# Will this change to a Trainium2 kernel pass its check?

The kernel runs 3 model parts in a row (pe, gru, lumina) on the 8 cores of one Trainium2 chip. It is written with Tile and Bass and kept as a source tree under src/, which a build step joins into one file. The check builds it, runs it in the instruction-level simulator with the race detector on, and compares the outputs with a reference. The source before the change passes.

## The change

~~~diff
--- a/src/pe/attention.py
+++ b/src/pe/attention.py
@@ -66,7 +66,7 @@
 def begin(k, p):
     s = State()
     s.maxes = [call for job in JOBS for call in max_units(k, s, job)]
-    k.pe.after(k.dve, p.turns[1, 1].done)
+    k.pe.after(k.dve, p.turns[1, 0].done)
     k.pe.after(k.pool, p.blank)
     for which in range(2):
         k.pe.after(k.act, p.raw[2, which])
@@ -74,12 +74,16 @@
         s.maxes.pop(0)()
     return s
 def run(k, p, s):
-    k.pe.after(k.dve, p.values[len(CHUNKS) - 1])
+    k.pe.after(k.dve, p.turns[2, 1].done)
     tables.use(k, tables.ATTENTION)
     maxes = s.maxes
     units = [unit for job in JOBS for unit in units_of(job)]
     later = {}
-    for _ in range(9 - 4 + LEAD):
+    for _ in range(9 - 4):
+        maxes.pop(0)()
+    p.rest()
+    k.pe.after(k.dve, p.turns[1, 0].sin)
+    for _ in range(LEAD):
         maxes.pop(0)()
     for i in range(len(units) + 2 + LATER[-1]):
         if i < len(units):
@@ -88,6 +92,7 @@
             maxes.pop(0)()
         if 2 <= i < len(units) + 2:
             job, t, tiles = units[i - 2]
+            k.pe.after(k.dve, p.values[2] if t + tiles > 8 else None)
             value(k, s, job, t, tiles)
             if t + tiles == TILES:
                 later[i + LATER[0]] = lambda job=job: invert(k, s, job)
--- a/src/pe/first.py
+++ b/src/pe/first.py
@@ -34,8 +34,10 @@
             angles.add(k, [(sb.pe_angn[:, a, c[0] : c[0] + c[1]], by_block(out, c)) for a, out in enumerate((sb.pe_cosT, sb.pe_sinT))])
         i = ROTATE.get(t)
         if i is not None:
-            project.turn(k, p, i, CHUNKS[i], angles.copied)
-            project.values(k, p, i, CHUNKS[i], marks[i][2], bias)
+            project.turn(k, p, i, CHUNKS[i], angles.copied, 1)
+            if i < 2:
+                project.turn(k, p, i, CHUNKS[i], angles.copied, 0)
+                project.values(k, p, i, CHUNKS[i], marks[i][2], bias)
         i = PRODUCTS.get(t)
         if i is not None:
             marks[i] = project.products(k, p, i, CHUNKS[i], [(k.act, n.copied[t - 2]), (k.dve, scaled)])
@@ -45,5 +47,10 @@
         if t == 12:
             s = attention.begin(k, p)
     k.norms, p.last, p.angles = n, marks[2][2], angles.copied
+    def rest():
+        k.pe.after(k.act, k.act.n)
+        project.turn(k, p, 2, CHUNKS[2], angles.copied, 0, project.BANK_SPARE)
+        project.values(k, p, 2, CHUNKS[2], marks[2][2], bias)
+    p.rest = rest
     return p, s
 
--- a/src/pe/layer.py
+++ b/src/pe/layer.py
@@ -29,16 +29,14 @@
     for key, out, in_ in (*load.output_weights(k), *load.up_weights(k), *load.down_weights(k)[:4]):
         k.stream.push(key, out, in_)
     projected, s = first.run(k, loads)
-    k.sp.after(k.dve, projected.turns[2, 1].done)
-    load.own_rows(k, loads.own)
-    for key, out, in_ in load.down_weights(k)[4:]:
-        k.stream.push(key, out, in_, [(k.dve, k.norms.rows[TILES - 1])])
-    for key, out, in_ in lumina_load.mod_weights(k)[:1]:
-        k.stream.push(key, out, in_, [(k.pe, projected.last)])
     k.pe.after(k.act, projected.angles)
     k.cols = vectors.turn(k, loads.late, project.BANK_SPARE)
     silu = mod.condition(k, (k.pool, k.cols))
     attention.run(k, projected, s)
+    k.sp.after(k.dve, projected.turns[2, 0].done)
+    load.own_rows(k, loads.own)
+    for key, out, in_ in (*load.down_weights(k)[4:], *lumina_load.mod_weights(k)[:1]):
+        k.stream.push(key, out, in_)
     warm(k, attention.BANKS_SCORE[1], 12)
     mod_loads = lumina_load.mod_weights(k)
     k.x.arrived(k.sp, "mix2")
--- a/src/pe/project.py
+++ b/src/pe/project.py
@@ -34,41 +34,40 @@
     _, _, t0, n, _, _ = chunk
     for line, mark in ready:
         k.pe.after(line, mark)
-    marks = []
-    for which, bank in enumerate((BANK_Q, BANK_K)):
+    marks = {}
+    for which, bank in ((1, BANK_K), (0, BANK_Q)):
         ps = sb.bank(bank)[:, 0:n]
         k.pe.after(k.act, s.raw.get((i - 1, which)))
         for c in range(KC):
             inst = nc.tensor.matmul(ps, lhsT=sb.w_qkv[:, which, c], rhs=sb.pe_hT[:, c, t0 : t0 + n], start=(c == 0), stop=(c == KC - 1))
-        marks.append(k.pe.mark(inst))
+        marks[which] = k.pe.mark(inst)
     ps = sb.bank(BANK_V)[:, 0:n]
     k.pe.after(k.dve, s.values.get(i - 1))
     for t in range(n // P):
         for c in range(KC):
             at = t0 + t * P
             inst = nc.tensor.matmul(ps[:, t * P : (t + 1) * P], lhsT=sb.pe_hT[:, c, at : at + P], rhs=sb.w_qkv[:, 2, c], start=(c == 0), stop=(c == KC - 1))
-    marks.append(k.pe.mark(inst))
+    marks[2] = k.pe.mark(inst)
     return marks
 def raw(k, s, i, n, marks):
-    for which, bank in enumerate((BANK_Q, BANK_K)):
+    for which, bank in ((1, BANK_K), (0, BANK_Q)):
         k.act.after(k.pe, marks[which])
         before = s.turns.get((i - 1, which))
         k.act.after(k.dve, before.sin if before else None)
         s.raw[i, which] = k.act.mark(
             k.nc.scalar.activation(out=k.sb.pe_qb[:, which, 0:n], in_=k.sb.bank(bank)[:, 0:n], func=ACT.Identity, bias=k.sb.v_cqk[:, which : which + 1], scale=1.0)
         )
-def turn(k, s, i, chunk, tables):
+def turn(k, s, i, chunk, tables, which, bank=None):
     sb = k.sb
     _, _, t0, n, _, _ = chunk
-    cols = slice(t0, t0 + n)
+    cols, dst = slice(t0, t0 + n), (sb.pe_qa, sb.pe_ka)[which]
     k.dve.after(k.act, tables)
-    for which, dst in enumerate((sb.pe_qa, sb.pe_ka)):
-        outs = [(slice(0, 64), dst[0:64, 0, cols]), (slice(64, 128), dst[0:64, 1, cols])]
-        before = s.turns.get((i - 1, which))
-        s.turns[i, which] = rope.rotate(
-            k, sb.pe_qb[:, which, 0:n], (k.act, s.raw[i, which]), n, sb.pe_cosT[:, cols], sb.pe_sinT[:, cols], BANKS_TURN[which],
-            (k.dve, before.sin if before else None), sb.pe_t1[:, which, 0:n], sb.pe_t2[:, which, 0:n], outs,
-        )
+    outs = [(slice(0, 64), dst[0:64, 0, cols]), (slice(64, 128), dst[0:64, 1, cols])]
+    before = s.turns.get((i - 1, which))
+    s.turns[i, which] = rope.rotate(
+        k, sb.pe_qb[:, which, 0:n], (k.act, s.raw[i, which]), n, sb.pe_cosT[:, cols], sb.pe_sinT[:, cols], BANKS_TURN[which] if bank is None else bank,
+        (k.dve, before.sin if before else None), sb.pe_t1[:, which, 0:n], sb.pe_t2[:, which, 0:n], outs,
+    )
 def values(k, s, i, chunk, mark, bias):
     nc, sb = k.nc, k.sb
     _, _, t0, n, _, _ = chunk
~~~

## Review

The change splits the rotation of queries and keys in src/pe/project.py and moves the last query turn into attention.run. What does src/pe/attention.py wait on before the move?

~~~text
$ cat -n src/pe/attention.py | sed -n '1,80p'
1	from src.common import banks, softmax, tables
2	from src.common.names import AXIS, P
3	from src.pe.config import CHUNKS, SCALE, TILES
4	PIECES = ((0, 640), (640, 640))
5	BANKS_MAX, BANKS_SCORE, BANKS_OUT = banks.of("max")[::2], banks.of("score"), banks.of("out")
6	JOBS = [(j, h) for j in range(len(CHUNKS)) for h in range(2)]
7	LEAD = 1
8	LATER = (1, 3)
9	class State:
10	    def __init__(self):
11	        self.max_ring, self.score_ring = softmax.Pass(BANKS_MAX), softmax.Pass(BANKS_SCORE)
12	        self.rows, self.scored, self.weighed, self.inverse, self.divided = {}, {}, {}, {}, {}
13	def max_units(k, s, job):
14	    sb, nc = k.sb, k.nc
15	    j, h = job
16	    _, _, t0, n, _, _ = CHUNKS[j]
17	    tiles = n // P
18	    def unit(t, i):
19	        k0, width = PIECES[i]
20	        softmax.max_unit(k, s.max_ring, sb.pe_qa[:, h, t0 + t * P : t0 + (t + 1) * P], sb.pe_ka[:, h], k0, width, sb.pe_m2[:, h, t, i : i + 1])
21	    def finish():
22	        m = sb.pe_m1[:, h, 0:tiles]
23	        k.dve.after(*s.max_ring.read[s.max_ring.count - 1])
24	        mark = k.dve.mark(nc.vector.reduce_max(out=m, in_=sb.pe_m2[:, h, 0:tiles], axis=AXIS.X))
25	        s.rows[job] = softmax.max_rows(k, m, mark, tiles, s.max_ring, sb.pe_qa[64:65, h, t0 : t0 + n])
26	    return [lambda t=t, i=i: unit(t, i) for i in range(2) for t in range(tiles)] + [finish]
27	def units_of(job):
28	    tiles = 512 // CHUNKS[job[0]][3]
29	    return [(job, t, tiles) for t in range(0, TILES, tiles)]
30	def score(k, s, job, t, tiles):
31	    sb, (j, h) = k.sb, job
32	    _, _, t0, n, _, _ = CHUNKS[j]
33	    probs = (sb.pe_PT0, sb.pe_PT1)[h]
34	    if t == 0:
35	        k.pe.after(k.dve, s.rows[job])
36	    free = (k.pe, s.weighed.get((j - 1, h, t + tiles - 1)))
37	    keys = [sb.pe_ka[:, h, u * P : (u + 1) * P] for u in range(t, t + tiles)]
38	    s.scored[job, t] = softmax.score_unit(k, s.score_ring, sb.pe_qa[:, h, t0 : t0 + n], keys, n, SCALE, probs[:, t : t + tiles, 0:n], free)
39	def value(k, s, job, t, tiles):
40	    sb, (j, h) = k.sb, job
41	    n = CHUNKS[j][3]
42	    probs = (sb.pe_PT0, sb.pe_PT1)[h]
43	    if t == 0:
44	        k.pe.after(k.dve, s.divided.get((j - 1, h)))
45	    for u in range(t, t + tiles):
46	        s.weighed[j, h, u] = softmax.value_unit(k, sb.bank(BANKS_OUT[h])[:, 0:n], sb.pe_va[:, u, h * P : h * P + P], probs[:, u, 0:n], s.scored[job, t], u == 0, u == TILES - 1)
47	def invert(k, s, job):
48	    sb, (j, h) = k.sb, job
49	    n = CHUNKS[j][3]
50	    mine, sums = softmax.halves(h == 1)
51	    k.act.after(k.pe, s.weighed[j, h, TILES - 1])
52	    k.act.after(k.dve, s.divided.get((j - 1, h)))
53	    k.act.chain(softmax.log(k, sb.pe_ln[mine, 0:n], sb.bank(BANKS_OUT[h])[sums, 0:n]))
54	    s.inverse[job] = k.act.mark(softmax.inverse(k, sb.pe_rl[mine, 0:n], sb.pe_ln[mine, 0:n]))
55	def divide(k, s, job):
56	    sb, (j, h) = k.sb, job
57	    _, _, _, n, each, own = CHUNKS[j]
58	    mine = softmax.halves(h == 1)[0]
59	    src = sb.bank(BANKS_OUT[h])[mine, 0:n].rearrange("p (c w) -> p c w", w=each)
60	    rec = sb.pe_rl[mine, 0:n].rearrange("p (c w) -> p c w", w=each)
61	    k.dve.after(k.act, s.inverse[job])
62	    s.divided[job] = k.dve.mark(k.nc.vector.tensor_mul(sb.pe_mix[mine, :, own : own + each], src, rec))
63	    if h == 1:
64	        k.pool.after(k.dve, s.divided[job])
65	        k.x.scatter(f"mix{j}", sb.pe_mixall[:, :, own : own + each], sb.pe_mix[:, :, own : own + each])
66	def begin(k, p):
67	    s = State()
68	    s.maxes = [call for job in JOBS for call in max_units(k, s, job)]
69	    k.pe.after(k.dve, p.turns[1, 1].done)
70	    k.pe.after(k.pool, p.blank)
71	    for which in range(2):
72	        k.pe.after(k.act, p.raw[2, which])
73	    for _ in range(4):
74	        s.maxes.pop(0)()
75	    return s
76	def run(k, p, s):
77	    k.pe.after(k.dve, p.values[len(CHUNKS) - 1])
78	    tables.use(k, tables.ATTENTION)
79	    maxes = s.maxes
80	    units = [unit for job in JOBS for unit in units_of(job)]
~~~

A maximum unit takes one tile of pe_qa and one key piece of pe_ka, 0 to 640 or 640 to 1280; begin runs four before any wait on the last turn. How does run interleave the remaining units?

~~~text
$ cat -n src/pe/attention.py | sed -n '76,125p'
76	def run(k, p, s):
77	    k.pe.after(k.dve, p.values[len(CHUNKS) - 1])
78	    tables.use(k, tables.ATTENTION)
79	    maxes = s.maxes
80	    units = [unit for job in JOBS for unit in units_of(job)]
81	    later = {}
82	    for _ in range(9 - 4 + LEAD):
83	        maxes.pop(0)()
84	    for i in range(len(units) + 2 + LATER[-1]):
85	        if i < len(units):
86	            score(k, s, *units[i])
87	        if maxes:
88	            maxes.pop(0)()
89	        if 2 <= i < len(units) + 2:
90	            job, t, tiles = units[i - 2]
91	            value(k, s, job, t, tiles)
92	            if t + tiles == TILES:
93	                later[i + LATER[0]] = lambda job=job: invert(k, s, job)
94	                later[i + LATER[1]] = lambda job=job: divide(k, s, job)
95	        if i in later:
96	            later[i]()
97	    return s
~~~

run scores unit i before a maximum unit, and values unit i two steps behind. What do the products, raw, turn and values in src/pe/project.py wait on, and which banks do they name?

~~~text
$ cat -n src/pe/project.py | sed -n '1,80p'
1	from src.common import banks, rope
2	from src.common.names import ACT, ALU, P
3	from src.pe.config import CHUNKS, KC
4	BANK_Q, BANK_K, BANKS_TURN, BANK_V, BANK_SPARE = (banks.of(n) for n in ("q", "k", "pair", "v", "spare"))
5	def fold(k, weights, early):
6	    nc, sb = k.nc, k.sb
7	    weights.done(k.pe)
8	    early.done(k.pe)
9	    ps, pv = sb.bank(BANK_Q), sb.bank(BANK_K)[:, 0:P]
10	    for i in range(2):
11	        for c in range(KC):
12	            nc.tensor.matmul(ps[:, i : i + 1], lhsT=sb.w_qkv[:, i, c], rhs=sb.v_ba[:, c : c + 1], start=(c == 0), stop=False)
13	        inst = nc.tensor.matmul(ps[:, i : i + 1], lhsT=sb.v_bqkv[:, i], rhs=sb.k_ones[0:1, 0:1], start=False, stop=True)
14	    qk = k.pe.mark(inst)
15	    for c in range(KC):
16	        nc.tensor.matmul(pv, lhsT=sb.v_ba[:, c : c + 1].broadcast_to([P, P]), rhs=sb.w_qkv[:, 2, c], start=(c == 0), stop=False)
17	    v = k.pe.mark(nc.tensor.matmul(pv, lhsT=sb.k_ones[0:1, :], rhs=sb.v_bqkv[:, 2], start=False, stop=True))
18	    early.done(k.dve)
19	    gains = k.dve.mark(nc.vector.tensor_copy(sb.v_gaf[:, :], sb.v_ga[:, :]))
20	    k.dve.after(k.pe, qk)
21	    nc.vector.tensor_copy(sb.v_cqk[:, :], ps[:, 0:2])
22	    k.act.after(k.pe, v)
23	    bias = k.act.mark(nc.scalar.copy(sb.pe_cvb[:, :], pv))
24	    k.dve.after(k.pe, v)
25	    k.dve.after(k.dve, gains)
26	    for c in range(KC):
27	        inst = nc.vector.tensor_scalar_mul(sb.w_qkv[:, :, c], sb.w_qkv[:, :, c], sb.v_gaf[:, c : c + 1])
28	    return k.dve.mark(inst), bias
29	class Chunks:
30	    def __init__(self):
31	        self.raw, self.turns, self.values = {}, {}, {}
32	def products(k, s, i, chunk, ready):
33	    nc, sb = k.nc, k.sb
34	    _, _, t0, n, _, _ = chunk
35	    for line, mark in ready:
36	        k.pe.after(line, mark)
37	    marks = []
38	    for which, bank in enumerate((BANK_Q, BANK_K)):
39	        ps = sb.bank(bank)[:, 0:n]
40	        k.pe.after(k.act, s.raw.get((i - 1, which)))
41	        for c in range(KC):
42	            inst = nc.tensor.matmul(ps, lhsT=sb.w_qkv[:, which, c], rhs=sb.pe_hT[:, c, t0 : t0 + n], start=(c == 0), stop=(c == KC - 1))
43	        marks.append(k.pe.mark(inst))
44	    ps = sb.bank(BANK_V)[:, 0:n]
45	    k.pe.after(k.dve, s.values.get(i - 1))
46	    for t in range(n // P):
47	        for c in range(KC):
48	            at = t0 + t * P
49	            inst = nc.tensor.matmul(ps[:, t * P : (t + 1) * P], lhsT=sb.pe_hT[:, c, at : at + P], rhs=sb.w_qkv[:, 2, c], start=(c == 0), stop=(c == KC - 1))
50	    marks.append(k.pe.mark(inst))
51	    return marks
52	def raw(k, s, i, n, marks):
53	    for which, bank in enumerate((BANK_Q, BANK_K)):
54	        k.act.after(k.pe, marks[which])
55	        before = s.turns.get((i - 1, which))
56	        k.act.after(k.dve, before.sin if before else None)
57	        s.raw[i, which] = k.act.mark(
58	            k.nc.scalar.activation(out=k.sb.pe_qb[:, which, 0:n], in_=k.sb.bank(bank)[:, 0:n], func=ACT.Identity, bias=k.sb.v_cqk[:, which : which + 1], scale=1.0)
59	        )
60	def turn(k, s, i, chunk, tables):
61	    sb = k.sb
62	    _, _, t0, n, _, _ = chunk
63	    cols = slice(t0, t0 + n)
64	    k.dve.after(k.act, tables)
65	    for which, dst in enumerate((sb.pe_qa, sb.pe_ka)):
66	        outs = [(slice(0, 64), dst[0:64, 0, cols]), (slice(64, 128), dst[0:64, 1, cols])]
67	        before = s.turns.get((i - 1, which))
68	        s.turns[i, which] = rope.rotate(
69	            k, sb.pe_qb[:, which, 0:n], (k.act, s.raw[i, which]), n, sb.pe_cosT[:, cols], sb.pe_sinT[:, cols], BANKS_TURN[which],
70	            (k.dve, before.sin if before else None), sb.pe_t1[:, which, 0:n], sb.pe_t2[:, which, 0:n], outs,
71	        )
72	def values(k, s, i, chunk, mark, bias):
73	    nc, sb = k.nc, k.sb
74	    _, _, t0, n, _, _ = chunk
75	    ps = sb.bank(BANK_V)[:, 0:n].rearrange("p (t f) -> p t f", f=P)
76	    a, tiles = t0 // P, n // P
77	    k.dve.after(k.pe, mark)
78	    k.dve.after(k.act, bias)
79	    for h, at in ((0, 0), (1, 192)):
80	        add = sb.pe_cvb[:, 64 * h : 64 * h + 64].unsqueeze(1).broadcast_to([P, tiles, 64])
~~~

products wait on raw of the previous chunk per bank and on values for BANK_V; raw waits on the previous rotation's sin; turn passes that sin as the wait. What does src/common/rope.py do with its bank and wait, and which engines does rotate use?

~~~text
$ cat -n src/common/rope.py | sed -n '1,80p'
1	from src.common.names import ALU, P
2	class Tables:
3	    def __init__(self, wide, bank):
4	        self.wide, self.bank, self.turned, self.copied = wide, bank, 0, 0
5	    def add(self, k, jobs):
6	        nc, sb = k.nc, k.sb
7	        k.pool.after(k.pe, self.turned)
8	        for i, (angles, _) in enumerate(jobs):
9	            n = angles.shape[1]
10	            for h in range(2):
11	                src = angles.unsqueeze(3).broadcast_to([P, n, 32, 2])
12	                spread = k.pool.mark(nc.gpsimd.tensor_copy(self.wide[:, 4 * i : 4 * i + n, h], src))
13	        k.pe.after(k.pool, spread)
14	        k.pe.after(k.act, self.copied)
15	        ps = sb.bank_bf(self.bank)
16	        for i, (angles, _) in enumerate(jobs):
17	            for t in range(angles.shape[1]):
18	                src = self.wide[:, 4 * i + t].rearrange("p h i two -> p (h i two)")
19	                inst = nc.tensor.transpose(ps[:, (4 * i + t) * P : (4 * i + t + 1) * P], src, sb.k_ident[:, :])
20	        self.turned = k.pe.mark(inst)
21	        k.act.after(k.pe, self.turned)
22	        for i, (angles, out) in enumerate(jobs):
23	            cols = ps[:, 4 * i * P : (4 * i + angles.shape[1]) * P]
24	            self.copied = k.act.mark(nc.scalar.copy(out, cols.rearrange("p (t c b) -> p t c b", c=8, b=16)))
25	class Turn:
26	    turned = sin = done = None
27	def rotate(k, raw, raw_mark, n, cos, sin, bank, bank_free, t1, t2, outs):
28	    nc, sb, r = k.nc, k.sb, Turn()
29	    ps = sb.bank(bank)[:, 0:n]
30	    k.pe.after(*raw_mark)
31	    k.pe.after(*bank_free)
32	    r.turned = k.pe.mark(nc.tensor.matmul(ps, lhsT=sb.k_turn[:, :], rhs=raw, start=True, stop=True))
33	    k.dve.after(*raw_mark)
34	    nc.vector.tensor_mul(t1, raw, cos)
35	    k.dve.after(k.pe, r.turned)
36	    r.sin = k.dve.chain(nc.vector.tensor_mul(t2, ps, sin))
37	    for rows, dst in outs:
38	        inst = nc.vector.tensor_tensor(out=dst, in0=t1[rows], in1=t2[rows], op=ALU.add)
39	    r.done = k.dve.mark(inst)
40	    return r
~~~

rotate makes the tensor engine write the bank after raw_mark and bank_free, and the vector engine read it; Tables.copied is an activation mark on BANK_SPARE. What numbers do the names pair, spare, max, score, out and v get in the bank list under src/common?

~~~text
$ grep -rnE . src/common/banks.py
1:from src.common.stages import STAGES
2:ROWS = (
3:    ("tile", (0, 1), "start", "qkv", ()),
4:    ("q", (2,), "start", "qkv", ()),
5:    ("k", (3,), "start", "qkv", ()),
6:    ("pair", (4, 5), "start", "qkv", ()),
7:    ("v", (6,), "start", "qkv", ()),
8:    ("spare", (7,), "start", "qkv", ()),
9:    ("max", (0, 1, 2, 3), "qkv", "att", ("tile", "q", "k")),
10:    ("score", (4, 5), "att", "att", ()),
11:    ("out", (6, 7), "att", "att", ()),
12:    ("own", (2, 3), "wo", "wo", ()),
13:    ("wo", (0, 1, 2, 3), "wo", "wo", ("own",)),
14:    ("norm", (4, 5), "wo", "wo", ()),
15:    ("mod", (7,), "wo", "up", ()),
16:    ("warm_wo", (6,), "wo", "wo", ()),
17:    ("up", (0, 1, 2, 3, 6, 7, 4, 5), "up", "up", ("mod",)),
18:    ("down", (0, 1, 2, 3), "down", "down", ()),
19:    ("rows0", (4, 7), "gru_out", "gru_out", ()),
20:    ("gate_a", (0, 1), "gru", "gru", ()),
21:    ("gate_b", (2, 3), "gru", "gru", ()),
22:    ("state", (5, 6), "down", "gru", ()),
23:    ("warm_gru", (7,), "gru", "gru", ()),
24:    ("rows1_late", (0, 1), "gru_out", "gru_out", ()),
25:    ("rows1_early", (3, 4), "l_wo", "l_wo", ()),
26:    ("turn_x", (5,), "gru_out", "l_in", ()),
27:    ("turn_n", (6,), "gru_out", "l_in", ()),
28:    ("angles", (7,), "l_in", "l_in", ()),
29:    ("warm_in", (2,), "l_in", "l_in", ()),
30:    ("pack", (0, 1, 2), "l_qkv", "l_qkv", ()),
31:    ("mean", (3, 4, 5), "l_qkv", "l_qkv", ()),
32:    ("l_v", (6, 7), "l_qkv", "l_qkv", ()),
33:    ("l_score", (0, 1, 2), "l_att", "l_att", ()),
34:    ("l_max", (3, 4, 5), "l_att", "l_att", ()),
35:    ("l_out", (3, 4, 5), "l_att", "l_att", ("l_max",)),
36:    ("l_row", (6,), "l_att", "l_att", ()),
37:    ("warm_att", (7,), "l_att", "l_att", ()),
38:    ("part", (0, 1, 2, 6), "l_wo", "l_wo", ()),
39:    ("sum", (7,), "l_wo", "l_wo", ()),
40:    ("l_norm", (3, 4), "l_wo", "l_wo", ("rows1_early",)),
(59 lines in all)
~~~

Spare is bank 7, pair is 4 and 5, v is 6, out is 6 and 7, score is 4 and 5. The hazards are bank 6 or 7 overwritten by value units, SBUF of pe_qb or pe_t1 reused, bank 7 read off the activation line, and sp order. Where in src/ are the tiles qb, t1, t2, cosT, sinT, cvb, PT0 and PT1 of the prefix pe declared?

~~~text
$ grep -rnE '"(pe_)?(qb|t1|t2|cosT|sinT|cvb|PT0|PT1|m2|angn|mix)"|pe_qb|pe_PT0|pe_cosT' src
src/pe/first.py:34:            angles.add(k, [(sb.pe_angn[:, a, c[0] : c[0] + c[1]], by_block(out, c)) for a, out in enumerate((sb.pe_cosT, sb.pe_sinT))])
src/pe/project.py:58:            k.nc.scalar.activation(out=k.sb.pe_qb[:, which, 0:n], in_=k.sb.bank(bank)[:, 0:n], func=ACT.Identity, bias=k.sb.v_cqk[:, which : which + 1], scale=1.0)
src/pe/project.py:69:            k, sb.pe_qb[:, which, 0:n], (k.act, s.raw[i, which]), n, sb.pe_cosT[:, cols], sb.pe_sinT[:, cols], BANKS_TURN[which],
src/pe/plan.py:14:    ("pe_qb", A0 + 24576, (P, 2, 512), BF, "start", "qkv"),
src/pe/plan.py:15:    ("pe_t1", A0 + 26624, (P, 2, 512), BF, "start", "qkv"),
src/pe/plan.py:16:    ("pe_t2", W_DN + 40960, (P, 2, 512), BF, "start", "qkv"),
src/pe/plan.py:17:    ("pe_cvb", A0 + 28672, (P, P), F32, "start", "qkv"),
src/pe/plan.py:21:    ("pe_cosT", A0 + 44544, (P, 1280), BF, "start", "qkv"),
src/pe/plan.py:22:    ("pe_sinT", A0 + 47104, (P, 1280), BF, "start", "qkv"),
src/pe/plan.py:25:    ("pe_angn", A0 + 52224, (P, 2, 10, 32), BF, "start", "qkv"),
src/pe/plan.py:27:    ("pe_PT0", A0, (P, 10, 512), BF, "att", "att"),
src/pe/plan.py:28:    ("pe_PT1", A0 + 10240, (P, 10, 512), BF, "att", "att"),
src/pe/plan.py:29:    ("pe_m2", A0 + 20480, (P, 2, 4, 2), F32, "att", "att"),
src/pe/plan.py:33:    ("pe_mix", A0 + 24768, (P, 8, 160), BF, "att", "wo"),
src/pe/attention.py:33:    probs = (sb.pe_PT0, sb.pe_PT1)[h]
src/pe/attention.py:42:    probs = (sb.pe_PT0, sb.pe_PT1)[h]
~~~

The placements are in src/pe/plan.py: pe_qb at A0 + 24576, pe_mix at A0 + 24768, and pe_t2 at W_DN + 40960. Which other tiles share bytes with pe_qb, pe_t1, pe_t2, pe_cvb, pe_cosT and pe_sinT?

~~~text
$ cat -n src/pe/plan.py | sed -n '1,60p'
1	from src.common.names import BF, F32, P
2	W_QKV, W_O, W_UP, W_DN, A0 = 4096, 10240, 26624, 92160, 157696
3	X_TILES = W_DN + 45056
4	DN_HEAD = 16
5	ROWS = (
6	    ("w_qkv", W_QKV, (P, 3, 8, P), BF, "start", "qkv"),
7	    ("w_o", W_O, (P, 8, 1024), BF, "start", "wo"),
8	    ("w_up", W_UP, (P, 8, 8, 512), BF, "start", "up"),
9	    ("w_dn", W_DN, (P, DN_HEAD, 1024), BF, "start", "down"),
10	    ("w_dn_tail", W_DN + DN_HEAD * 2048, (P, 32 - DN_HEAD, 1024), BF, "att", "down"),
11	    ("pe_x", X_TILES, (P, 10, 1024), BF, "start", "qkv"),
12	    ("pe_hT", A0, (P, 8, 1280), BF, "start", "qkv"),
13	    ("pe_hn", W_DN + 32768, (P, 4, 1024), BF, "start", "qkv"),
14	    ("pe_qb", A0 + 24576, (P, 2, 512), BF, "start", "qkv"),
15	    ("pe_t1", A0 + 26624, (P, 2, 512), BF, "start", "qkv"),
16	    ("pe_t2", W_DN + 40960, (P, 2, 512), BF, "start", "qkv"),
17	    ("pe_cvb", A0 + 28672, (P, P), F32, "start", "qkv"),
18	    ("pe_qa", A0 + 29184, (P, 2, 1280), BF, "start", "att"),
19	    ("pe_ka", A0 + 34304, (P, 2, 1280), BF, "start", "att"),
20	    ("pe_va", A0 + 39424, (P, 10, 256), BF, "start", "att"),
21	    ("pe_cosT", A0 + 44544, (P, 1280), BF, "start", "qkv"),
22	    ("pe_sinT", A0 + 47104, (P, 1280), BF, "start", "qkv"),
23	    ("pe_mixall", A0 + 49664, (P, 8, 160), BF, "start", "wo"),
24	    ("v_bqkv", A0 + 53504, (1, 3, P), BF, "start", "qkv"),
25	    ("pe_angn", A0 + 52224, (P, 2, 10, 32), BF, "start", "qkv"),
26	    ("pe_angx", W_DN + 43008, (P, 8, 2, 32, 2), BF, "start", "qkv"),
27	    ("pe_PT0", A0, (P, 10, 512), BF, "att", "att"),
28	    ("pe_PT1", A0 + 10240, (P, 10, 512), BF, "att", "att"),
29	    ("pe_m2", A0 + 20480, (P, 2, 4, 2), F32, "att", "att"),
30	    ("pe_m1", A0 + 20608, (P, 2, 4), BF, "att", "att"),
31	    ("pe_ln", A0 + 20672, (P, 512), F32, "att", "att"),
32	    ("pe_rl", A0 + 22720, (P, 512), F32, "att", "att"),
33	    ("pe_mix", A0 + 24768, (P, 8, 160), BF, "att", "wo"),
34	    ("pe_xo", A0 + 44544, (P, 2, 1024), BF, "att", "att"),
35	    ("pe_xT", A0 + 52224, (P, 8, 160), BF, "att", "wo"),
36	    ("pe_x2", A0, (P, 8, 160), F32, "wo", "down"),
37	    ("pe_x2b", A0 + 5120, (P, 8, 160), BF, "wo", "wo"),
38	    ("pe_c", A0 + 7680, (P, 8, 160), F32, "wo", "wo"),
39	    ("pe_sq", A0 + 12800, (P, 8, 160), BF, "wo", "wo"),
40	    ("pe_h2", A0 + 15360, (P, 8, 160), BF, "wo", "up"),
41	    ("pe_rstd", A0 + 17920, (P, 2, 160), F32, "wo", "wo"),
42	    ("pe_hid", A0 + 29184, (P, 32, 160), BF, "up", "down"),
43	    ("pe_y0", A0 + 19200, (P, 8, 160), BF, "down", "l_wo"),
44	    ("pe_y0n", A0 + 21760, (P, 2, 1024), BF, "down", "gru_out"),
45	)
~~~

pe_xo covers pe_cosT and the first 1536 bytes of pe_sinT, w_dn_tail starts at W_DN + 32768 and covers pe_t2 and pe_hn, pe_rl ends at A0 + 24768 over the first 192 bytes of pe_qb, pe_mix covers more of pe_qb and part of pe_t1. In src/pe/layer.py, what follows the moved loads?

~~~text
$ cat -n src/pe/layer.py | sed -n '1,70p'
1	from src.common import banks, consts, tables, vectors
2	from src.common.lines import Batch
3	from src.common.warm import warm
4	from src.gru import layer as gru_layer
5	from src.lumina import layer as lumina_layer
6	from src.lumina import load as lumina_load
7	from src.lumina import mod
8	from src.pe import attention, first, load, mlp, output, project
9	from src.pe.config import TILES
10	class Loads:
11	    def __init__(self, k):
12	        tc = k.tc
13	        self.early, self.late, self.consts, self.qkv = (Batch(tc, n) for n in ("early", "late", "consts", "qkv"))
14	        self.angles, self.own = Batch(tc, "angles"), Batch(tc, "own")
15	        self.x = [Batch(tc, f"x{t}") for t in range(TILES)]
16	def start(k):
17	    loads = Loads(k)
18	    load.x_tiles(k, loads.x)
19	    consts.load(k, loads.consts)
20	    load.projection_weights(k, loads.qkv)
21	    vectors.load_early(k, loads.early)
22	    load.angles(k, loads.angles)
23	    vectors.load_late(k, loads.late)
24	    return loads
25	def run(k):
26	    nc, sb = k.nc, k.sb
27	    loads = start(k)
28	    loads.x[TILES - 1].done(k.sp)
29	    for key, out, in_ in (*load.output_weights(k), *load.up_weights(k), *load.down_weights(k)[:4]):
30	        k.stream.push(key, out, in_)
31	    projected, s = first.run(k, loads)
32	    k.sp.after(k.dve, projected.turns[2, 1].done)
33	    load.own_rows(k, loads.own)
34	    for key, out, in_ in load.down_weights(k)[4:]:
35	        k.stream.push(key, out, in_, [(k.dve, k.norms.rows[TILES - 1])])
36	    for key, out, in_ in lumina_load.mod_weights(k)[:1]:
37	        k.stream.push(key, out, in_, [(k.pe, projected.last)])
38	    k.pe.after(k.act, projected.angles)
39	    k.cols = vectors.turn(k, loads.late, project.BANK_SPARE)
40	    silu = mod.condition(k, (k.pool, k.cols))
41	    attention.run(k, projected, s)
42	    warm(k, attention.BANKS_SCORE[1], 12)
43	    mod_loads = lumina_load.mod_weights(k)
44	    k.x.arrived(k.sp, "mix2")
45	    for (key, out, in_), free in zip(mod_loads[1:3], ((k.pe, s.weighed[2, 1, 9]), (k.dve, s.divided[2, 1]))):
46	        k.stream.push(key, out, in_, [free])
47	    x_mark = output.own_transposed(k, loads.own, (s.max_ring.read[s.max_ring.count - 1],) * 2)
48	    k.stream.push(*mod_loads[3], [(k.dve, x_mark)])
49	    def idle(i):
50	        if i == 0:
51	            k.pe.after(k.dve, s.divided[2, 1])
52	            mod.columns(k, silu, (6, 7))
53	            warm(k, banks.of("warm_wo"), 4)
54	        else:
55	            k.mod = mod.columns(k, silu, (0, 1, 2, 3, 4, 5, 8))
56	            warm(k, banks.of("warm_wo"), 4)
57	    h2 = output.run(k, x_mark, s, idle)
58	    tables.use(k, tables.GELU)
59	    act, x2_mark = mlp.up(k, h2, (mod.BANK, mod.send(k, k.mod, h2)))
60	    tables.use(k, tables.GATES)
61	    for line in (k.act, k.dve):
62	        k.x.departed(line, k.x.sent)
63	    gru_layer.prefetch(k)
64	    lumina_layer.prefetch_early(k)
65	    entry = gru_layer.Entry(k, gru_layer.small_loads(k, [(k.pe, k.wo_done)]))
66	    return mlp.down(k, act, x2_mark, entry.chunk), entry
~~~

layer.py now pushes down_weights[4:] and the first mod weight with no wait list after own_rows, behind attention.run. How do after, mark and chain of src/common/lines.py count, and does k.act.n in the new wait name all marked activation instructions?

~~~text
$ cat -n src/common/lines.py | sed -n '1,40p'
1	class Line:
2	    def __init__(self, tc, engine, name):
3	        self.e, self.name = engine, name
4	        self.sem = tc.alloc_semaphore(f"line_{name}")
5	        self.n = 0
6	        self.seen = {}
7	    def mark(self, inst):
8	        inst.then_inc(self.sem, 1)
9	        self.n += 1
10	        return self.n
11	    def chain(self, inst):
12	        value = self.mark(inst)
13	        self.after(self, value)
14	        return value
15	    def after(self, line, value):
16	        if value and self.seen.get(line.name, 0) < value:
17	            self.e.wait_ge(line.sem, value)
18	            self.seen[line.name] = value
19	class Batch:
20	    def __init__(self, tc, name):
21	        self.name, self.sem, self.n = name, tc.alloc_semaphore(f"batch_{name}"), 0
22	    def load(self, engine, out, in_):
23	        engine.dma_start(out=out, in_=in_).then_inc(self.sem, 16)
24	        self.n += 16
25	        return self
26	    def done(self, line):
27	        if line.seen.get(self.name, 0) < self.n:
28	            line.e.wait_ge(self.sem, self.n)
29	            line.seen[self.name] = self.n
~~~

Marks count per engine and after waits for the count, so k.act.n covers marked activation work. In softmax.py, which engine frees the maximum ring, and where do score and value units wait?

~~~text
$ cat -n src/common/softmax.py | sed -n '1,70p'
1	from src.common.names import ACT, AXIS, P
2	class Pass:
3	    def __init__(self, banks):
4	        self.banks, self.count, self.written, self.read = banks, 0, {}, {}
5	    def take(self, k):
6	        u = self.count
7	        self.count += 1
8	        if u >= len(self.banks):
9	            k.pe.after(*self.read[u - len(self.banks)])
10	        return u, self.banks[u % len(self.banks)]
11	def max_unit(k, ring, q, keys, k0, n, out):
12	    nc = k.nc
13	    u, bank = ring.take(k)
14	    ps = k.sb.bank(bank, 2)
15	    for at in range(0, n, 512):
16	        m = min(512, n - at)
17	        inst = nc.tensor.matmul(ps[:, at : at + m], lhsT=q, rhs=keys[:, k0 + at : k0 + at + m], start=True, stop=True)
18	    ring.written[u] = k.pe.mark(inst)
19	    k.dve.after(k.pe, ring.written[u])
20	    ring.read[u] = (k.dve, k.dve.mark(nc.vector.reduce_max(out=out, in_=ps[:, 0:n], axis=AXIS.X)))
21	def max_rows(k, m, mark, count, ring, q_row):
22	    nc = k.nc
23	    u, bank = ring.take(k)
24	    ps = k.sb.bank(bank)[64:65, 0 : count * P]
25	    k.pe.after(k.dve, mark)
26	    for i in range(count):
27	        inst = nc.tensor.matmul(ps[:, i * P : (i + 1) * P], lhsT=m[:, i : i + 1], rhs=k.sb.k_minus[:, :], start=True, stop=True)
28	    ring.written[u] = k.pe.mark(inst)
29	    k.dve.after(k.pe, ring.written[u])
30	    ring.read[u] = (k.dve, k.dve.mark(nc.vector.tensor_copy(q_row, ps)))
31	    return ring.read[u][1]
32	def score_unit(k, ring, q, keys, n, scale, probs, probs_free):
33	    nc = k.nc
34	    u, bank = ring.take(k)
35	    ps = k.sb.bank(bank)[:, 0 : len(keys) * n].rearrange("p (t n) -> p t n", n=n)
36	    for t, tile in enumerate(keys):
37	        inst = nc.tensor.matmul(ps[:, t], lhsT=tile, rhs=q, start=True, stop=True)
38	    ring.written[u] = k.pe.mark(inst)
39	    k.act.after(k.pe, ring.written[u])
40	    k.act.after(*probs_free)
41	    ring.read[u] = (k.act, k.act.mark(nc.scalar.activation(out=probs, in_=ps, func=ACT.Exp, scale=scale)))
42	    return ring.read[u][1]
43	def value_unit(k, out, values, probs, probs_mark, first, last):
44	    k.pe.after(k.act, probs_mark)
45	    return k.pe.mark(k.nc.tensor.matmul(out, lhsT=values, rhs=probs, start=first, stop=last))
46	def halves(odd):
47	    return (slice(64, 128), slice(0, 64)) if odd else (slice(0, 64), slice(64, 128))
48	def log(k, out, sums):
49	    return k.nc.scalar.activation(out=out, in_=sums, func=ACT.Ln)
50	def inverse(k, out, logs):
51	    return k.nc.scalar.activation(out=out, in_=logs, func=ACT.Exp, scale=-1.0)
~~~

Maximum ring units are freed by the vector engine two back, so unit 11 at step 1 waits for read 9, issued behind the late values; this points at bank 6 and 7 ordering. In src/common/vectors.py, which engine reads the spare bank in turn, and what mark comes out?

~~~text
$ cat -n src/common/vectors.py | sed -n '30,80p'
30	    assert i + count <= rows
31	    return k.sb.v_cols[:, at + i : at + i + count]
32	def rows_of(ap):
33	    flat = ap[:, :].flatten() if len(ap.shape) == 2 else ap[:]
34	    return flat.rearrange("(r p) -> r p", p=P)
35	def load_early(k, batch):
36	    sb, ins, engine = k.sb, k.ins, k.nc.scalar
37	    batch.load(engine, sb.v_ga[:, :], ins["pe_g_a"][:].rearrange("(p c) -> p c", c=8))
38	    batch.load(engine, sb.v_ba[:, :], ins["pe_b_a"][:].rearrange("(p c) -> p c", c=8))
39	    for i, name in enumerate(("pe_b_q", "pe_b_k", "pe_b_v")):
40	        batch.load(engine, sb.v_bqkv[:, i], ins[name][:].rearrange("(r p) -> r p", r=1))
41	def load_late(k, batch):
42	    ins, engine = k.ins, k.nc.sync
43	    for name, n in LIST:
44	        batch.load(engine, k.sb.v_rows[COL[name][0] : COL[name][0] + n, :], rows_of(ins[name]))
45	    for name, a, b in HEADS:
46	        at = COL[name][0]
47	        for i, src in enumerate((a, b)):
48	            batch.load(engine, k.sb.v_rows[at : at + 1, 64 * i : 64 * i + 64], ins[src][:].rearrange("(r p) -> r p", r=1))
49	def turn(k, batch, bank):
50	    nc, sb = k.nc, k.sb
51	    n = N_ALL
52	    ps = sb.bank_bf(bank)[:, 0:n]
53	    batch.done(k.pe)
54	    k.act.after(k.pe, k.pe.mark(nc.tensor.transpose(ps, sb.v_rows[0:n, :], sb.k_ident[0:n, 0:n])))
55	    k.pool.after(k.act, k.act.mark(nc.scalar.copy(sb.v_cols[:, 0:n], ps)))
56	    nc.gpsimd.tensor_mul(sb.v_bols[:, :], col(k, "pe_b_o", 0, 8), col(k, "pe_ls_a", 0, 8))
57	    return k.pool.chain(nc.gpsimd.tensor_mul(sb.v_bdls[:, :], col(k, "pe_b_down", 0, 8), col(k, "pe_ls_m", 0, 8)))
~~~

vectors.turn reads bank 7 only in a marked activation copy, so the wait on k.act.n covers bank 7. What are the length and count of CHUNKS in src/pe/config.py?

~~~text
$ grep -rnE . src/pe/config.py
1:from src.common.names import CORES, P
2:TOKENS, WIDTH, HIDDEN = 1280, 1024, 4096
3:KC = WIDTH // P
4:HEAD = 64
5:TILES = TOKENS // P
6:OWN = TOKENS // CORES
7:SLOTS = 16
8:EPS = 1e-5
9:SCALE = 0.125
10:CHUNKS = ((0, 4, 0, 512, 64, 0), (4, 4, 512, 512, 64, 64), (8, 2, 1024, 256, 32, 128))
11:def by_block(ap, chunk):
12:    _, blocks, at, n, _, _ = chunk
13:    return ap[:, at : at + n].rearrange("p (c i b) -> p i c b", c=CORES, i=blocks)
~~~

Chunk 0 has 512 columns and nine maximum entries per head. All the hazards named have closing lines, with each engine taken as completing in order. Does the check on the changed kernel agree with a pass?

## Verdict

1. The change rotates keys first and moves the last query rotation and values behind nine maximum entries, with bank 7 for the rotation.
2. Bank 7: vectors.turn lines 54-55 read it in a marked activation copy; the wait on k.act.n covers that.
3. Banks 4 and 5: run waits for turns[2, 1].done and turns[1, 0].sin before scores.
4. Banks 6 and 7 weigh most. values[2] was awaited at the start of run; now the explicit wait applies only for t + tiles > 8. Chunk 0 has 512 columns: eight maximum units and one row unit (0 to 8) precede rest. LEAD is unit 9; its vector read follows the late values. Unit 11, at step 1, waits for read 9 (softmax.py line 9), and the first value comes at step 2. So banks 6 and 7 are ordered.
5. pe_va tiles 8 and 9 have the explicit wait. Chunk 2 query maxima come after unit 11.
6. pe_rl and pe_mix overlap pe_qb and pe_t1, but are written after value units. pe_PT0 and pe_PT1 overlap pe_hT, read before scores.
7. sp waits for turns[2, 0].done, which follows norms.rows on the vector engine and, through the rotation matmul, projected.last. That covers down_weights[4:] and the first mod weight.
8. No cycle: k.act.n names earlier work. Likely it passes.

Forecast: passes.

## The check

~~~text
tile_stack_pe_gru_lumina.py: 46 modules, 1824 lines
Relative error of output 0 in the simulator: 2.944e-03
Relative error of output 1 in the simulator: 3.911e-03
Relative error of output 2 in the simulator: 4.374e-03
1 passed
~~~

## What the pass rests on

The check agreed: one passed, with relative errors of 2.944e-03, 3.911e-03 and 4.374e-03, so it does not show which order carries the change. Without the wait on k.act.n in rest, does anything else order the late rotation on bank 7 behind the activation copy of vectors.turn?

The wait on k.act.n in rest of src/pe/first.py guards bank 7. vectors.turn transposes v_rows into that bank and the activation engine copies it to v_cols (vectors.py lines 54-55). The late query rotation then writes the same bank from the tensor engine. Its other waits are on raw[2, 0], marked earlier than that copy, and on vector marks issued before it. Without the wait nothing read orders the copy before the matmul, so the race detector should likely report a race on PSUM bank 7.

~~~diff
--- a/src/pe/first.py
+++ b/src/pe/first.py
@@ -48,7 +48,6 @@
             s = attention.begin(k, p)
     k.norms, p.last, p.angles = n, marks[2][2], angles.copied
     def rest():
-        k.pe.after(k.act, k.act.n)
         project.turn(k, p, 2, CHUNKS[2], angles.copied, 0, project.BANK_SPARE)
         project.values(k, p, 2, CHUNKS[2], marks[2][2], bias)
     p.rest = rest
~~~

Data race: the race detector likely raises RaceCondition between the rotation matmul of the tensor engine and the activation copy in vectors.turn, both on bank 7 of psum_banks.

~~~text
tile_stack_pe_gru_lumina.py: 46 modules, 1823 lines
E   concourse.bass_interp.WorkerRaceCondition: Worker process crashed during simulation: 1 (exit code 1), 2 (exit code 1), 3 (exit code 1), 4 (exit code 1), 5 (exit code 1), 6 (exit code 1), 7 (exit code 1), 8 (exit code 1)
E   Worker 1 raised bass_rust.PsumBankConflict: PSUM bank conflict (core 0): PE WRITE(psum_banks) and the earlier Activation READ(psum_banks) both use PSUM bank 7, partitions 0-31, and nothing orders them: the earlier instruction is Activation instruction #34 and engine PE is only synchronized with Activation instructions through #33. Two engines may not access one 2048-byte PSUM bank within the same 32-partition quadrant at the same time, reads included and whether or not their bytes overlap (here partitions 0-127 on Activation and 0-127 on PE): the bank is one single-ported RAM per partition and the hardware does not arbitrate. On trn2 the NEFF runs to completion and NRT reports TRAINIUM_NC_ERROR_TYPE_PSUM_COLLISION (NRT_EXEC_COMPLETED_WITH_ERR, code 1004), a colliding read can return corrupted data and a colliding Activation or DVE write is mostly dropped; measured for every pairing of a PE write, an Activation read or write and a DVE read or write in one block, clean across quadrants and across banks. Order the two with a semaphore wait, or put them on different banks. (neuron-cc
E   Prior Instruction I-856 : ACT TensorCopy wait:S[line_pe]>=34 out=[dt.float32@timed_kernel/v_cols_106_set:[[128, 128], [1, 104]]] in=[dt.bfloat16@psum_banks_set+7168:[[8192, 128], [1, 104]]]  update:S[line_act]++1 layer=timed_kernel
E   Current Instruction I-899 :  PE Matmult out=[dt.float32@psum_banks_set+3584:[[4096, 128], [1, 256]]] in=[dt.bfloat16@timed_kernel/pe_qb_124_set:[[1024, 128], [1, 256]], dt.bfloat16@timed_kernel/k_mats_101_set+128:[[512, 128], [1, 128]]] start_tensor_calc=True stop_tensor_calc=True tile_size=(128, 128) tile_position=(0, 0)  update:S[line_pe]++1 layer=timed_kernel
E   Prior READ AP: PhysicalAccessPattern(ap=[[8192, 128], [1, 104]], offset=7168, dtype=dt.bfloat16, dynamic_ap_info=None, memref='psum_banks', memsetref='psum_banks_set', shape_register=None, bass_ap=None)
E   Current WRITE AP: PhysicalAccessPattern(ap=[[4096, 128], [1, 256]], offset=3584, dtype=dt.float32, dynamic_ap_info=None, memref='psum_banks', memsetref='psum_banks_set', shape_register=None, bass_ap=None)
E   Prior Instruction Traceback:
E     File "test_sim_stack_pe_gru_lumina.py", line 1161, in test_tile_stack_pe_gru_lumina
E       _rtest()
E     File "test_sim_stack_pe_gru_lumina.py", line 867, in test_tile_stack_pe_gru_lumina
E       _ret = tile_stack_pe_gru_lumina_kernel(tc, ins, outs)
E     File "src/main.py:35, in tile_stack_pe_gru_lumina_kernel
E       schedule__run(k)
E     File "src/schedule.py:12, in schedule__run
E       schedule__stages(k)
E     File "src/schedule.py:17, in schedule__stages
E       y, entry = pe_layer__run(k)
E     File "src/pe/layer.py:33, in pe_layer__run
E       k.cols = common_vectors__turn(k, loads.late, pe_project__BANK_SPARE)
E     File "src/common/vectors.py:55, in common_vectors__turn
E       k.pool.after(k.act, k.act.mark(nc.scalar.copy(sb.v_cols[:, 0:n], ps)))
E   Current Instruction Traceback:
E     File "test_sim_stack_pe_gru_lumina.py", line 1161, in test_tile_stack_pe_gru_lumina
E       _rtest()
E     File "test_sim_stack_pe_gru_lumina.py", line 867, in test_tile_stack_pe_gru_lumina
E       _ret = tile_stack_pe_gru_lumina_kernel(tc, ins, outs)
E     File "src/main.py:35, in tile_stack_pe_gru_lumina_kernel
E       schedule__run(k)
E     File "src/schedule.py:12, in schedule__run
E       schedule__stages(k)
E     File "src/schedule.py:17, in schedule__stages
E       y, entry = pe_layer__run(k)
E     File "src/pe/layer.py:35, in pe_layer__run
E       pe_attention__run(k, projected, s)
E     File "src/pe/attention.py:84, in pe_attention__run
E       p.rest()
E     File "src/pe/first.py:51, in rest
E       pe_project__turn(k, p, 2, pe_config__CHUNKS[2], angles.copied, 0, pe_project__BANK_SPARE)
E     File "src/pe/project.py:67, in pe_project__turn
E       s.turns[i, which] = common_rope__rotate(
E     File "src/common/rope.py:32, in common_rope__rotate
E       r.turned = k.pe.mark(nc.tensor.matmul(ps, lhsT=sb.k_turn[:, :], rhs=raw, start=True, stop=True))
E   (The other workers' errors are in this exception's `raised`, and on stderr.)
1 failed
~~~

## Why

In rest of src/pe/first.py, the tensor engine's wait on k.act.n holds the late query rotation until the activation copy in vectors.turn (src/common/vectors.py line 55) has read bank 7 of psum_banks. With that wait the kernel passed. Without it, worker 1 raised PsumBankConflict between that copy, activation instruction #34, and the matmul of src/common/rope.py line 32, with PE synchronized with Activation only through #33. The runs do not isolate the ordering of bank 6, pe_va or the loads on sp.

To carry away: where vectors.turn or the late rotation came to write bank 7 behind an activation copy that reads it, the versions that passed had a tensor-engine wait reaching that copy's mark before the write, and the version whose late rotation lacked it failed.

Read before the verdict: src/pe/attention.py:1-80, src/pe/attention.py:76-125, src/pe/project.py:1-80, src/common/rope.py:1-80, src/pe/plan.py:1-60, src/pe/layer.py:1-70, src/common/lines.py:1-40, src/common/softmax.py:1-70, src/common/vectors.py:30-80.
